# Will this change to a Trainium2 kernel pass its check?

The kernel runs 3 model parts in a row (ditl, mixerb, mamba370) on the 8 cores of one Trainium2 chip. It is written with Tile and Bass and kept as a source tree under src/, which a build step joins into one file. The check builds it, runs it in the instruction-level simulator with the race detector on, and compares the outputs with a reference. The source before the change passes.

## The change

~~~diff
--- a/src/common/owner.py
+++ b/src/common/owner.py
@@ -1,8 +1,8 @@
 from typing import NamedTuple
 from src.common.arena import Buf
 from src.common.pe import accumulate
+from src.common.roles import OWN
 from src.common.types import ALU, BF16, CORES, F32, P
-OWN = P // CORES
 GQ = CORES
 Q = 4
 class Rows(NamedTuple):
--- a/src/common/roles.py
+++ b/src/common/roles.py
@@ -1,16 +1,29 @@
 import numpy as np
 from concourse import bass
-from src.common.types import CORES, F32, P
+from src.common.arena import Buf
+from src.common.types import ALU, BF16, CORES, F32, P
 GROUPS, QUARTERS = 2, 4
+OWN = P // CORES
 ALL = ("core_a", "core_b", "hbm")
 GROUP = "core_a"
 QUARTER = ("core_b", "hbm")
-def load_mask(k):
-    rows = np.zeros((CORES, P, GROUPS), np.float32)
+def bufs(first, last):
+    return [
+        Buf("roles", (GROUPS + OWN,), F32, first, last),
+        Buf("group_ident", (GROUPS, P), BF16, first, last),
+        Buf("own_pick", (GROUPS, GROUPS * OWN), BF16, first, last),
+    ]
+def load(k):
+    table = np.zeros((CORES, P, GROUPS + OWN), np.float32)
     for core in range(CORES):
-        rows[core, :, core // QUARTERS] = 1.0
-    table = k.nc.inline_tensor(rows, name="group_masks")
-    out = k.sb["group_mask"]
-    k.nc.sync.dma_start(out=out[:], in_=table[bass.ds(k.mine, 1), :, :].rearrange("o p g -> (o p) g"))
-    return out
+        table[core, :, core // QUARTERS] = 1.0
+        table[core, core * OWN + np.arange(OWN), GROUPS + np.arange(OWN)] = 1.0
+    rows = k.nc.inline_tensor(table, name="core_roles")
+    return [("roles", rows[bass.ds(k.mine, 1), :, :].rearrange("o p c -> (o p) c"))]
+def matrices(k):
+    nc, sb, roles = k.nc, k.sb, k.sb["roles"]
+    nc.gpsimd.memset(sb["own_pick"][:], 0.0)
+    for g in range(GROUPS):
+        nc.gpsimd.tensor_scalar(sb["group_ident"][:, g, :], k.const.ident[:], roles[:, g : g + 1], None, ALU.mult)
+        nc.gpsimd.tensor_copy(sb["own_pick"][:, g, g * OWN : (g + 1) * OWN], roles[:, GROUPS:])
 
--- a/src/ditl/modulation.py
+++ b/src/ditl/modulation.py
@@ -1,5 +1,7 @@
 from src.common.owner import OWN, Q
 from src.common.pe import fold_bias
+from src.common.project import OWNED, WIDTH
+from src.common.roles import GROUPS
 from src.common.types import ACT, ALU, CORES, P
 from src.ditl.config import HALVES, MODS, TILES
 def activate(k, cols):
@@ -52,8 +54,14 @@
     nc, sb = k.nc, k.sb
     for n in ("att", "ff"):
         nc.gpsimd.tensor_tensor(sb[f"ditl_gated_{n}"][:], sb[f"ditl_bias_{n}"][:], sb[f"ditl_gate_{n}"][:], ALU.mult)
-    for half in HALVES:
-        nc.gpsimd.tensor_tensor(sb[f"ditl_x1_{half}"][:], sb[f"ditl_x_own_{half}"][:], sb["ditl_gated_att"][:], ALU.add)
+    for half, first in HALVES.items():
+        bank = k.ps.take((WIDTH,))
+        for g in range(GROUPS):
+            x = sb[f"ditl_x{first // P + g}"]
+            for q in range(Q):
+                out = bank[q * OWNED : (q + 1) * OWNED, :]
+                nc.tensor.matmul(out, lhsT=sb["own_pick"][:, g, :], rhs=x[:, q * WIDTH : (q + 1) * WIDTH], start=g == 0, stop=g == 1)
+        nc.vector.tensor_tensor(sb[f"ditl_x1_{half}"][:], bank[:], sb["ditl_gated_att"][:], ALU.add)
 def shift(k, cols):
     fold_bias(k, k.sb["ditl_up_bias"], k.sb["ditl_w_up"], k.sb["ditl_up_shift"], cols["b_up"])
 
--- a/src/ditl/plan.py
+++ b/src/ditl/plan.py
@@ -11,7 +11,7 @@
 OWNED = 2 * owner.OWN
 def bufs(start):
     one = [
-        *(Buf(f"ditl_x{i}", (D,), BF16, start, "ditl_norm") for i in range(4)),
+        *(Buf(f"ditl_x{i}", (D,), BF16, start, "ditl_attn") for i in range(4)),
         Buf("ditl_xhat", (4, D), BF16, "ditl_norm", "ditl_norm"),
         Buf("ditl_w_mod0", (TILES, MODS[0]), BF16, start, "ditl_norm"),
         Buf("ditl_w_mod1", (TILES, MODS[1]), BF16, start, "ditl_attn"),
@@ -44,7 +44,6 @@
             Buf(f"ditl_mix_{half}", (2, P), BF16, "ditl_attn", "ditl_proj"),
             Buf(f"ditl_mixT_{half}", (CORES, OWNED), BF16, "ditl_attn", "ditl_ffn"),
             Buf(f"ditl_mix_in_{half}", (CORES, OWNED), BF16, start, "ditl_ffn"),
-            Buf(f"ditl_x_own_{half}", (256,), BF16, start, "ditl_proj"),
             Buf(f"ditl_x1_{half}", (256,), F32, "ditl_attn", LAST),
             Buf(f"ditl_xhat1_{half}", (256,), BF16, "ditl_proj", LAST),
             Buf(f"ditl_h1T_{half}", (TILES, OWNED), BF16, "ditl_proj", LAST),
@@ -72,8 +71,6 @@
     bias = k.ins["ditl_b_mod"][my_mods(k, step)].rearrange("(o n) -> o n", o=1)
     loads = [(f"ditl_b_mod{step}", [(k.sb[f"ditl_b_mod{step}"][:1, :], bias)])]
     return loads + [(f"ditl_w_mod{step}", tiled(k.ins["ditl_w_mod"][:, my_mods(k, step)]))]
-def own_rows(k, tile):
-    return k.ins["ditl_x"][bass.ds(k.mine * owner.OWN + tile * P, owner.OWN), :]
 def early_loads(k):
     return [(f"ditl_x{i}", k.ins["ditl_x"][i * P : (i + 1) * P, :]) for i in range(4)]
 def qkv_loads(k):
@@ -85,13 +82,6 @@
     wide = lambda view, n: view.to_broadcast([view.shape[0], n, 256])
     loads.append(("ditl_bias_att", [(att[:], wide(chunks["ditl_b_o"], quarter))]))
     loads.append(("ditl_bias_ff", [(ff[g * 64 : (g + 1) * 64, :], wide(chunks["ditl_b_down"], owner.OWN)) for g in range(2)]))
-    for half, first in HALVES.items():
-        tile, parts = k.sb[f"ditl_x_own_{half}"], []
-        for q in range(owner.Q):
-            for g in range(2):
-                at = q * quarter + g * owner.OWN
-                parts.append((tile[at : at + owner.OWN, :], own_rows(k, first // P + g)[:, q * 256 : (q + 1) * 256]))
-        loads.append((f"ditl_x_own_{half}", parts))
     return loads
 def late_loads(k, *names):
     return [(f"ditl_{n}", tiled(k.ins[f"ditl_{n}"])) for n in names]
--- a/src/mamba370/plan.py
+++ b/src/mamba370/plan.py
@@ -17,6 +17,8 @@
         Buf("mamba_rows", (HEADS,), BF16, always, "mamba_in"),
         Buf("mamba_per_head", (3, HEADS), F32, start, "mamba_ssd"),
         Buf("mamba_skip", (2, P), BF16, start, "mamba_ssd"),
+        Buf("mamba_tap_rows", (2 * CHANNELS,), BF16, always, "mamba_in"),
+        Buf("mamba_tap_cols", (4, TAPS), F32, start, "mamba_in"),
         Buf("mamba_taps", (4 * TAPS, P), BF16, start, "mamba_ssd"),
         Buf("mamba_xhat", (2, UNIQUE * P), BF16, "mamba_norm", "mamba_norm"),
         Buf("mamba_hT", (UNIQUE, 256), BF16, "mamba_norm", "mamba_ssd"),
@@ -41,12 +43,11 @@
     ]
 INBOXES = ["mamba_y_in", "mamba_all"]
 def vectors(k):
-    mine, taps = bass.ds(k.mine * CHANNELS, CHANNELS), k.ins["mamba370_taps"]
-    out = {}
-    for j in range(TAPS):
-        out[f"tap{j}v"] = taps[j : j + 1, mine].rearrange("o (n p) -> (o n) p", p=P)
-        out[f"tap{j}pg"] = taps[j : j + 1, INNER:].rearrange("o (n p) -> (o n) p", p=P)
-    return out | {"g_a": rows_of(k.ins["mamba370_g_a"]), "g_o": rows_of(k.ins["mamba370_g_o"])}
+    return {n: rows_of(k.ins[f"mamba370_{n}"]) for n in ("g_a", "g_o")}
+def tap_loads(k):
+    rows, taps = k.sb["mamba_tap_rows"], k.ins["mamba370_taps"]
+    own = bass.ds(k.mine * CHANNELS, CHANNELS)
+    return [("mamba_tap_rows", [(rows[:TAPS, :CHANNELS], taps[:, own]), (rows[:TAPS, CHANNELS:], taps[:, INNER:])])]
 def loads(k):
     w, u = k.sb["mamba_w"], k.ins["mamba370_w_u"]
     own = bass.ds(k.mine * CHANNELS, CHANNELS)
--- a/src/mamba370/weights.py
+++ b/src/mamba370/weights.py
@@ -1,5 +1,5 @@
-from src.common.pe import diagonal, pick
-from src.common.types import ACT, ALU, P
+from src.common.pe import diagonal, pick, transpose
+from src.common.types import ACT, ALU, BF16, P
 from src.mamba370.config import HEAD, HEADS, TAPS, TILES, UNIQUE
 from src.mamba370.plan import ROW_VECTORS
 def fold_gain(k, cols, tiles):
@@ -11,12 +11,14 @@
             nc.vector.scalar_tensor_tensor(eff[:, c, :], w[:, r, :], g[:, r : r + 1], eff[:, c, :], ALU.mult, ALU.add)
 def half_gain(k, cols):
     k.nc.gpsimd.tensor_scalar(k.sb["mamba_half_gain"][:], cols["g_o"], 0.5, None, ALU.mult)
-def taps(k, cols):
-    d = k.sb["mamba_taps"]
-    for j in range(TAPS):
-        for i in range(4):
-            col = cols[f"tap{j}v"][:, i : i + 1] if i < 2 else cols[f"tap{j}pg"][:, i - 2 : i - 1]
-            diagonal(k, d[:, 4 * i + j, :], col, 0.5)
+def taps(k):
+    rows, cols, bank = k.sb["mamba_tap_rows"], k.sb["mamba_tap_cols"], k.ps.take((4, TAPS), BF16)
+    for i in range(4):
+        transpose(k, bank[:, i, :], rows[:TAPS, i * P : (i + 1) * P])
+    k.nc.vector.tensor_copy(cols[:], bank[:])
+    for i in range(4):
+        for j in range(TAPS):
+            diagonal(k, k.sb["mamba_taps"][:, 4 * i + j, :], cols[:, i, j : j + 1], 0.5)
 def heads(k):
     nc, out, bank = k.nc, k.sb["mamba_per_head"], k.ps.take((3, HEADS))
     nc.scalar.preload_act_table_set("natural_log_exp_and_others")
--- a/src/schedule.py
+++ b/src/schedule.py
@@ -1,15 +1,12 @@
 from contextlib import ExitStack
 from concourse import mybir
-from src.common import consts, layout
-from src.common.arena import Buf
+from src.common import consts, layout, roles
 from src.common.columns import Columns
 from src.common.columns import bufs as column_bufs
 from src.common.exchange import Link
 from src.common.kernel import Kernel
 from src.common.pe import warm
-from src.common.roles import load_mask
 from src.common.stream import Stream
-from src.common.types import BF16, F32, P
 from src.ditl import ffn, modulation, norm_in, proj, qkv
 from src.ditl import plan as ditl
 from src.ditl.attention import Attention
@@ -25,9 +22,8 @@
 BY_HAND = {mybir.EngineType.PE, mybir.EngineType.Activation, mybir.EngineType.DVE, mybir.EngineType.Pool}
 def plan():
     first, last = STAGES[0], STAGES[-1]
-    roles = [Buf("group_mask", (2,), F32, first, last), Buf("group_ident", (2, P), BF16, first, last)]
-    late = column_bufs("late", 60, "ditl_norm", "ditl_ffn", last)
-    shared = [*consts.bufs(first, last), *layout.bufs(first, last), *roles, *late]
+    late = column_bufs("late", 44, "ditl_mod", "ditl_ffn", last)
+    shared = [*consts.bufs(first, last), *layout.bufs(first, last), *roles.bufs(first, last), *late]
     return [*shared, *ditl.bufs(first), *mixer.bufs(first, ("ditl_attn", "ditl_proj")), *mamba.bufs(first, "ditl_ffn")]
 def run(tc, ins, outs):
     with ExitStack() as stack:
@@ -42,20 +38,22 @@
         first_layer(k, cols)
         second_layer(k)
         third_layer(k)
-def small_loads(k):
+def small_loads(k, part):
+    if part == 0:
+        k.late = Columns(k, "late", mixer.vectors(k.ins) | mamba.vectors(k))
+        k.stream.feed(k.late.loads, k.nc.scalar)
+        return
     for name in ("mixerb_bias_rows", "mamba_rows"):
         k.nc.gpsimd.memset(k.sb[name][:], 0.0)
-    k.stream.feed(ditl.small_loads(k))
-    k.mask = load_mask(k)
-    k.late = Columns(k, "late", mixer.vectors(k.ins) | mamba.vectors(k))
-    k.stream.feed(mixer.row_loads(k, "mixerb_bias_rows", [k.ins[n] for n in mixer.BIASES]))
-    k.stream.feed(mixer.row_loads(k, "mamba_rows", [k.ins[f"mamba370_{n}"] for n in mamba.ROW_VECTORS]))
-    k.stream.feed(k.late.loads)
+    k.stream.feed(ditl.small_loads(k), k.nc.scalar)
+    k.stream.feed(mixer.row_loads(k, "mixerb_bias_rows", [k.ins[n] for n in mixer.BIASES]), k.nc.scalar)
+    k.stream.feed(mixer.row_loads(k, "mamba_rows", [k.ins[f"mamba370_{n}"] for n in mamba.ROW_VECTORS]), k.nc.scalar)
 def first_layer(k, cols):
     at = k.sb.enter
     at("ditl_mod")
     cols.turn()
     modulation.activate(k, cols)
+    small_loads(k, 0)
     at("ditl_norm")
     banks = norm_in.banks(k)
     warm(k, 4)
@@ -67,14 +65,16 @@
         norm_in.rows(k, t)
         norm_in.turn(k, t, banks)
         warm(k, 3)
+    small_loads(k, 1)
     qkv.prepare(k)
     k.lay = layout.Layout(k)
     modulation.selectors(k)
+    roles.matrices(k)
     warm(k, 6)
     modulation.first_norm(k)
     k.stream.feed(ditl.mod_loads(k, 1))
+    k.stream.feed(roles.load(k) + mamba.tap_loads(k))
     k.stream.feed(ditl.late_loads(k, "w_o", "w_up", "w_down"))
-    small_loads(k)
     norm_in.modulate(k, banks)
     at("ditl_qkv")
     qkv.keys(k, cols)
@@ -127,8 +127,6 @@
         mlps["crit"].down(2 * g + 1, "v")
         mlps["crit"].send(g)
     k.late.turn()
-    for g in range(2):
-        k.nc.vector.tensor_scalar(k.sb["group_ident"][:, g, :], k.const.ident[:], k.mask[:, g : g + 1], None, consts.ALU.mult)
     ends["rest"].product()
     ends["rest"].sum()
     token.column_sums(k, 0)
@@ -146,7 +144,7 @@
     ffn.Mlp(k, "crit").store(HALVES["crit"])
     at("mixerb_channel0")
     channel.norm(k, 0, banks, late, lambda: warm(k, 8))
-    channel.mlp_part(k, 0, lambda: weights.taps(k, late))
+    channel.mlp_part(k, 0, lambda: weights.taps(k))
     rest.up(0)
     k.end.residual()
     token.column_sums(k, 1)
~~~

## Review

The diff adds roles.matrices and roles.load, calls the first ahead of the feed of the second in src/schedule.py, splits small_loads, and rebuilds the residual input with own_pick matmuls. What order do the stages and emissions of src/schedule.py have around these places?

~~~text
$ cat -n src/schedule.py | sed -n '1,80p'
1	from contextlib import ExitStack
2	from concourse import mybir
3	from src.common import consts, layout
4	from src.common.arena import Buf
5	from src.common.columns import Columns
6	from src.common.columns import bufs as column_bufs
7	from src.common.exchange import Link
8	from src.common.kernel import Kernel
9	from src.common.pe import warm
10	from src.common.roles import load_mask
11	from src.common.stream import Stream
12	from src.common.types import BF16, F32, P
13	from src.ditl import ffn, modulation, norm_in, proj, qkv
14	from src.ditl import plan as ditl
15	from src.ditl.attention import Attention
16	from src.ditl.config import FFN, HALVES
17	from src.mamba370 import in_proj, out_proj, ssd, weights
18	from src.mamba370 import norm_in as mamba_norm
19	from src.mamba370 import plan as mamba
20	from src.mixerb import channel, token
21	from src.mixerb import plan as mixer
22	from src.mixerb import rows as mixer_rows
23	STAGES = ["start", *ditl.STAGES, *mixer.STAGES, *mamba.STAGES, "end"]
24	SENDS = 26
25	BY_HAND = {mybir.EngineType.PE, mybir.EngineType.Activation, mybir.EngineType.DVE, mybir.EngineType.Pool}
26	def plan():
27	    first, last = STAGES[0], STAGES[-1]
28	    roles = [Buf("group_mask", (2,), F32, first, last), Buf("group_ident", (2, P), BF16, first, last)]
29	    late = column_bufs("late", 60, "ditl_norm", "ditl_ffn", last)
30	    shared = [*consts.bufs(first, last), *layout.bufs(first, last), *roles, *late]
31	    return [*shared, *ditl.bufs(first), *mixer.bufs(first, ("ditl_attn", "ditl_proj")), *mamba.bufs(first, "ditl_ffn")]
32	def run(tc, ins, outs):
33	    with ExitStack() as stack:
34	        k = Kernel(tc, ins, outs, stack, plan(), STAGES)
35	        k.link = Link(k, stack, [*ditl.INBOXES, *mixer.INBOXES, *mamba.INBOXES], SENDS)
36	        stack.enter_context(tc.manual_schedule(engines=BY_HAND))
37	        k.const, k.stream = consts.Consts(k), Stream(k)
38	        cols = Columns(k, "ditl", ditl.vectors(k))
39	        k.stream.feed(cols.loads, k.nc.scalar)
40	        k.stream.feed(ditl.mod_loads(k, 0))
41	        k.stream.feed(ditl.early_loads(k))
42	        first_layer(k, cols)
43	        second_layer(k)
44	        third_layer(k)
45	def small_loads(k):
46	    for name in ("mixerb_bias_rows", "mamba_rows"):
47	        k.nc.gpsimd.memset(k.sb[name][:], 0.0)
48	    k.stream.feed(ditl.small_loads(k))
49	    k.mask = load_mask(k)
50	    k.late = Columns(k, "late", mixer.vectors(k.ins) | mamba.vectors(k))
51	    k.stream.feed(mixer.row_loads(k, "mixerb_bias_rows", [k.ins[n] for n in mixer.BIASES]))
52	    k.stream.feed(mixer.row_loads(k, "mamba_rows", [k.ins[f"mamba370_{n}"] for n in mamba.ROW_VECTORS]))
53	    k.stream.feed(k.late.loads)
54	def first_layer(k, cols):
55	    at = k.sb.enter
56	    at("ditl_mod")
57	    cols.turn()
58	    modulation.activate(k, cols)
59	    at("ditl_norm")
60	    banks = norm_in.banks(k)
61	    warm(k, 4)
62	    mod = modulation.product(k, 0)
63	    modulation.send(k, 0, mod)
64	    k.stream.feed(ditl.qkv_loads(k), behind=k.link.last_send)
65	    warm(k, 6)
66	    for t in range(4):
67	        norm_in.rows(k, t)
68	        norm_in.turn(k, t, banks)
69	        warm(k, 3)
70	    qkv.prepare(k)
71	    k.lay = layout.Layout(k)
72	    modulation.selectors(k)
73	    warm(k, 6)
74	    modulation.first_norm(k)
75	    k.stream.feed(ditl.mod_loads(k, 1))
76	    k.stream.feed(ditl.late_loads(k, "w_o", "w_up", "w_down"))
77	    small_loads(k)
78	    norm_in.modulate(k, banks)
79	    at("ditl_qkv")
80	    qkv.keys(k, cols)
~~~

The lines show the order: modulation.selectors at line 72, then mod_loads at 75; the diff puts roles.matrices after 72 and the feed of roles.load after 75. Open hazards: roles read by gpsimd before its load, memory of late columns and tap rows, the banks of the own_pick matmuls, partition offsets, scalar queue order. Does Stream.feed emit its transfers at the call?

~~~text
$ cat -n src/common/stream.py | sed -n '1,60p'
1	from src.common.order import hold
2	from src.common.types import P
3	RING = 28
4	LOADED = 16
5	def tiled(tensor):
6	    return tensor.rearrange("(n p) m -> p n m", p=P)
7	class Stream:
8	    def __init__(self, k):
9	        self.k, self.at = k, 0
10	        self.ring = [k.tc.alloc_semaphore(f"stream{i}") for i in range(RING)]
11	    def _turn(self):
12	        self.at += 1
13	        return self.ring[(self.at - 1) % RING]
14	    def feed(self, loads, queue=None, behind=None):
15	        queue = queue or self.k.nc.sync
16	        for name, src in loads:
17	            tile, done, sem = self.k.sb[name], {}, self._turn()
18	            parts = src if isinstance(src, list) else [(tile[:], src)]
19	            with self.k.tc.tile_critical(name=f"load_{name}", done=done) as section:
20	                for out, view in parts:
21	                    queue.dma_start(out=out, in_=view).then_inc(sem, LOADED)
22	                done[sem, LOADED * len(parts)] = [tile[:]]
23	            if behind is not None:
24	                hold(self.k, section, behind, "the send before is through")
~~~

How does the arena place buffers, and what does an access to a buffer whose load comes later get?

~~~text
$ cat -n src/common/arena.py | sed -n '1,80p'
1	from typing import NamedTuple
2	from src.common.types import P, SIZE
3	ROOM = 196 * 1024
4	class Buf(NamedTuple):
5	    name: str
6	    shape: tuple
7	    dtype: object
8	    first: str
9	    last: str
10	    @property
11	    def bytes(self):
12	        n = SIZE[self.dtype]
13	        for d in self.shape:
14	            n *= d
15	        return -(-n // 64) * 64
16	def pack(bufs, stages):
17	    when = {s: i for i, s in enumerate(stages)}
18	    span = {b.name: (when[b.first], when[b.last]) for b in bufs}
19	    placed, at = [], {}
20	    for b in sorted(bufs, key=lambda b: (span[b.name][0] - span[b.name][1], span[b.name][0], -b.bytes)):
21	        lo, hi = span[b.name]
22	        assert lo <= hi, b
23	        busy = sorted((at[o.name], at[o.name] + o.bytes) for o in placed if span[o.name][0] <= hi and lo <= span[o.name][1])
24	        spot = 0
25	        for start, end in busy:
26	            if spot + b.bytes <= start:
27	                break
28	            spot = max(spot, end)
29	        at[b.name] = spot
30	        placed.append(b)
31	    top = max(at[b.name] + b.bytes for b in bufs)
32	    assert top <= ROOM, f"the plan needs {top} bytes of a partition"
33	    return at
34	class Arena:
35	    def __init__(self, pool, bufs, stages):
36	        self.pool = pool
37	        self.bufs = {b.name: b for b in bufs}
38	        assert len(self.bufs) == len(bufs), "two buffers share a name"
39	        self.at = pack(bufs, stages)
40	        self.tiles = {}
41	        self.when = {s: i for i, s in enumerate(stages)}
42	        self.now = 0
43	    def enter(self, stage):
44	        assert self.when[stage] >= self.now, f"{stage} comes too late"
45	        self.now = self.when[stage]
46	    def __getitem__(self, name):
47	        b = self.bufs[name]
48	        assert self.when[b.first] <= self.now <= self.when[b.last], f"{name} is not planned for stage {self.now}"
49	        if name not in self.tiles:
50	            self.tiles[name] = self.pool.tile([P, *b.shape], b.dtype, name=name, tag=name, offset=self.at[name])
51	        return self.tiles[name]
~~~

Stream.feed emits its transfers at the call, with one of the 28 ring semaphores per load and a promised count of 16 per part; the arena returns the same tile, without a wait, for any planned stage. So roles.matrices is emitted before the writer of roles. What do the libraries do with a read of a tile that nothing wrote before?

~~~text
$ grep -rnE 'uninit|unwritten|never written|not written|before.*writ|undefined read|read.*before' lib/concourse
(library or docs, not printed)
~~~

The earlier lines do not show what an early read meets. Which pages of docs/ describe unwritten memory, the order of emission and the done counts of a critical section?

~~~text
$ grep -rnE 'uninit|unwritten|never written|not written|done=|emission order|program order|garbage' docs
(library or docs, not printed)
~~~

The grep in lib/ pointed to an uninitialised-read switch at lib/concourse/timeline_sim.py line 176; the one in docs/ to done at docs/trainium-docs/programming-models/02-tile.md lines 118 to 160 and to the matmul group check in 02-psum.md line 169. What orders accesses before a section with done, against its own transfer?

~~~text
$ cat -n docs/trainium-docs/programming-models/02-tile.md | sed -n '116,166p'
(library or docs, not printed)
~~~

Which lines of the simulator, of Tile's sources and of the Rust stubs carry a check of uninitialised reads?

~~~text
$ grep -rnE '(raise|assert|Error|def|:).*([Uu]ninitiali[sz]ed.?[Rr]ead|no writer|read of .*(tile|memory)|has not been written|nothing (has )?w)' lib/concourse
(library or docs, not printed)
~~~

The gpsimd readers of roles stand in roles.matrices, as the diff shows; of the functions called around it, selectors and first_norm stand in modulation.py. What do product, selectors, first_norm and the residual function access, and does anything there hold the roles access back?

~~~text
$ cat -n src/ditl/modulation.py | sed -n '1,62p'
1	from src.common.owner import OWN, Q
2	from src.common.pe import fold_bias
3	from src.common.types import ACT, ALU, CORES, P
4	from src.ditl.config import HALVES, MODS, TILES
5	def activate(k, cols):
6	    nc, cond = k.nc, cols["cond"]
7	    th, twice = k.small(TILES, "tanh"), k.small(TILES, "twice")
8	    nc.scalar.activation(th[:], cond, ACT.Tanh, scale=0.5)
9	    nc.vector.scalar_tensor_tensor(twice[:], th[:], 1.0, cond, ALU.add, ALU.mult)
10	    nc.vector.tensor_scalar(k.sb["ditl_act"][:], twice[:], 0.5, None, ALU.mult)
11	def product(k, step):
12	    bank, n = k.ps.take((MODS[step],)), MODS[step]
13	    for c in range(TILES):
14	        k.nc.tensor.matmul(bank[:1, :n], lhsT=k.sb["ditl_act"][:, c : c + 1], rhs=k.sb[f"ditl_w_mod{step}"][:, c, :], start=c == 0, stop=c == TILES - 1)
15	    return bank
16	def send(k, step, bank):
17	    out = k.sb[f"ditl_mod_out{step}"]
18	    k.nc.vector.tensor_tensor(out[:1, :], bank[:1, :], k.sb[f"ditl_b_mod{step}"][:1, :], ALU.add)
19	    pattern, sizes = ("R o (p c) -> S (o p) R c", {"p": 32}) if step == 0 else ("R o c -> S (R o) c", {})
20	    k.link.gather(k.sb[f"ditl_mod{step}"][: 32 if step == 0 else CORES], out[:1, :], pattern, **sizes)
21	def first_norm(k):
22	    nc, sb = k.nc, k.sb
23	    both, inbox = sb["ditl_norm0"], sb["ditl_mod0"]
24	    for r in range(4):
25	        k.landed = nc.vector.tensor_copy(both[32 * r : 32 * (r + 1), :, :], inbox[:32, r::4, :])
26	    nc.vector.tensor_scalar(both[:, 1, :], both[:, 1, :], 1.0, None, ALU.add)
27	def selectors(k):
28	    sel, ident = k.sb["ditl_select"], k.const.ident
29	    k.nc.gpsimd.memset(sel[:CORES], 0.0)
30	    for i, gate in enumerate((0, 3)):
31	        for q in range(Q):
32	            row = 2 * gate + q // 2
33	            order = ("b (q g t) -> b g q t", "b (g q t) -> b g q t")[i]
34	            out = sel[:CORES, i, q % 2, :].rearrange(order, g=2, q=Q)[:, :, q, :]
35	            wide = ident[:CORES, row : row + 1].unsqueeze(2).to_broadcast([CORES, 2, OWN])
36	            k.nc.gpsimd.tensor_copy(out, wide)
37	def spread(k):
38	    nc, sb, rows = k.nc, k.sb, k.sb["ditl_mod1"]
39	    for i, n in enumerate(("att", "ff")):
40	        bank = k.ps.take((256,))
41	        for half in range(2):
42	            part = rows[:CORES, half * 256 : (half + 1) * 256]
43	            nc.tensor.matmul(bank[:], lhsT=sb["ditl_select"][:CORES, i, half, :], rhs=part, start=half == 0, stop=half == 1)
44	        nc.scalar.copy(sb[f"ditl_gate_{n}"][:], bank[:])
45	    bank = k.ps.take((4, 4))
46	    for c in range(4):
47	        nc.tensor.matmul(bank[:, c, :], lhsT=rows[:CORES, c * P : (c + 1) * P], rhs=k.const.ident[:CORES, 2:6], start=True, stop=True)
48	    both = bank[:].rearrange("p c (i h) -> p i h c", i=2)
49	    nc.scalar.copy(sb["ditl_up_shift"][:].rearrange("p (h c) -> p h c", h=2), both[:, 0])
50	    nc.vector.tensor_scalar(sb["ditl_gain1"][:].rearrange("p (h c) -> p h c", h=2), both[:, 1], 1.0, None, ALU.add)
51	def residuals(k):
52	    nc, sb = k.nc, k.sb
53	    for n in ("att", "ff"):
54	        nc.gpsimd.tensor_tensor(sb[f"ditl_gated_{n}"][:], sb[f"ditl_bias_{n}"][:], sb[f"ditl_gate_{n}"][:], ALU.mult)
55	    for half in HALVES:
56	        nc.gpsimd.tensor_tensor(sb[f"ditl_x1_{half}"][:], sb[f"ditl_x_own_{half}"][:], sb["ditl_gated_att"][:], ALU.add)
57	def shift(k, cols):
58	    fold_bias(k, k.sb["ditl_up_bias"], k.sb["ditl_w_up"], k.sb["ditl_up_shift"], cols["b_up"])
~~~

Nothing in modulation.py lines 21 to 36 loads roles or holds it back; the Tile page says that, in a section with done=, Tile has a body instruction wait until preceding work on its own tensors is through, and has code after the section, where it depends on how the body used a tile listed there, wait for that tile's value. A reader of roles emitted before the section is not such later code. Do the plan's sizes fit ROOM, and does late fit 44? What are the sizes and spans in src/ditl/plan.py?

~~~text
$ cat -n src/ditl/plan.py | sed -n '1,80p'
1	from concourse import bass
2	from src.common import owner
3	from src.common.arena import Buf
4	from src.common.columns import bufs as column_bufs
5	from src.common.columns import rows_of
6	from src.common.stream import tiled
7	from src.common.types import BF16, CORES, F32, P
8	from src.ditl.config import D, FFN, HALVES, HEAD, HEADS, HIDDEN, MODS, ROWS, TILES
9	STAGES = ["ditl_mod", "ditl_norm", "ditl_qkv", "ditl_attn", "ditl_proj", "ditl_ffn"]
10	LAST = "mamba_out"
11	OWNED = 2 * owner.OWN
12	def bufs(start):
13	    one = [
14	        *(Buf(f"ditl_x{i}", (D,), BF16, start, "ditl_norm") for i in range(4)),
15	        Buf("ditl_xhat", (4, D), BF16, "ditl_norm", "ditl_norm"),
16	        Buf("ditl_w_mod0", (TILES, MODS[0]), BF16, start, "ditl_norm"),
17	        Buf("ditl_w_mod1", (TILES, MODS[1]), BF16, start, "ditl_attn"),
18	        *(Buf(f"ditl_b_mod{i}", (n,), BF16, start, "ditl_attn") for i, n in enumerate(MODS)),
19	        *column_bufs("ditl", 15, start, "ditl_mod", LAST),
20	        Buf("ditl_act", (TILES,), BF16, "ditl_mod", "ditl_attn"),
21	        *(Buf(f"ditl_mod_out{i}", (n,), (F32, BF16)[i], "ditl_mod", "ditl_attn") for i, n in enumerate(MODS)),
22	        Buf("ditl_mod0", (CORES, TILES), F32, start, "ditl_norm"),
23	        Buf("ditl_mod1", (MODS[1],), BF16, start, "ditl_attn"),
24	        Buf("ditl_norm0", (2, TILES), F32, "ditl_norm", "ditl_norm"),
25	        Buf("ditl_gain1", (TILES,), F32, "ditl_attn", LAST),
26	        Buf("ditl_select", (2, 2, P), BF16, start, "ditl_proj"),
27	        *(Buf(f"ditl_gate_{n}", (256,), F32, "ditl_attn", LAST) for n in ("att", "ff")),
28	        *(Buf(f"ditl_bias_{n}", (256,), BF16, start, LAST) for n in ("att", "ff")),
29	        *(Buf(f"ditl_gated_{n}", (256,), F32, "ditl_attn", LAST) for n in ("att", "ff")),
30	        Buf("ditl_up_shift", (TILES,), BF16, "ditl_attn", "ditl_ffn"),
31	        Buf("ditl_up_bias", (HIDDEN // P,), F32, "ditl_attn", LAST),
32	        *(Buf(f"ditl_w_{n}", (TILES, P), BF16, start, "ditl_attn") for n in "qkv"),
33	        Buf("ditl_hT", (TILES, ROWS), BF16, "ditl_norm", "ditl_attn"),
34	        Buf("ditl_qT", (HEADS, ROWS), BF16, start, "ditl_proj"),
35	        Buf("ditl_kT", (ROWS,), BF16, "ditl_qkv", "ditl_proj"),
36	        Buf("ditl_v", (HEADS, 4, HEAD + 2), BF16, start, "ditl_proj"),
37	        Buf("ditl_w_o", (TILES, D), BF16, start, "ditl_ffn"),
38	        Buf("ditl_w_up", (TILES, HIDDEN), BF16, start, "mixerb_channel1"),
39	        Buf("ditl_w_down", (HIDDEN // P, D), BF16, start, "mixerb_channel1"),
40	    ]
41	    for half in HALVES:
42	        one += [
43	            Buf(f"ditl_pT_{half}", (HEADS, 4, 256), BF16, "ditl_attn", "ditl_proj"),
44	            Buf(f"ditl_mix_{half}", (2, P), BF16, "ditl_attn", "ditl_proj"),
45	            Buf(f"ditl_mixT_{half}", (CORES, OWNED), BF16, "ditl_attn", "ditl_ffn"),
46	            Buf(f"ditl_mix_in_{half}", (CORES, OWNED), BF16, start, "ditl_ffn"),
47	            Buf(f"ditl_x_own_{half}", (256,), BF16, start, "ditl_proj"),
48	            Buf(f"ditl_x1_{half}", (256,), F32, "ditl_attn", LAST),
49	            Buf(f"ditl_xhat1_{half}", (256,), BF16, "ditl_proj", LAST),
50	            Buf(f"ditl_h1T_{half}", (TILES, OWNED), BF16, "ditl_proj", LAST),
51	            Buf(f"ditl_h1T_all_{half}", (CORES, TILES, OWNED), BF16, start, "mixerb_channel1"),
52	            Buf(f"ditl_hid_{half}", (HIDDEN // P, 256), BF16, "ditl_ffn", LAST),
53	            Buf(f"ditl_x1_sums_{half}", (256,), F32, "ditl_proj", LAST),
54	            *owner.bufs(FFN[half], start, "ditl_ffn", {"crit": "mixerb_token0", "rest": LAST}[half]),
55	        ]
56	    return one + [Buf("ditl_stat", (2,), F32, "ditl_ffn", "end"), Buf("ditl_stats", (CORES, 2), F32, start, "end")]
57	INBOXES = ["ditl_mod0", "ditl_mod1", "ditl_stats"]
58	for h in HALVES:
59	    INBOXES += [f"ditl_mix_in_{h}", f"ditl_h1T_all_{h}", *owner.inboxes(FFN[h])]
60	def my_mods(k, i):
61	    return bass.ds(k.mine * MODS[i] + i * 2 * D, MODS[i])
62	def vectors(k):
63	    ins = k.ins
64	    return {
65	        "cond": ins["ditl_cond"].rearrange("o (n p) -> (o n) p", p=P),
66	        "b_q": rows_of(ins["ditl_b_q"]),
67	        "b_k": rows_of(ins["ditl_b_k"]),
68	        "b_v": rows_of(ins["ditl_b_v"]),
69	        "b_up": rows_of(ins["ditl_b_up"]),
70	    }
71	def mod_loads(k, step):
72	    bias = k.ins["ditl_b_mod"][my_mods(k, step)].rearrange("(o n) -> o n", o=1)
73	    loads = [(f"ditl_b_mod{step}", [(k.sb[f"ditl_b_mod{step}"][:1, :], bias)])]
74	    return loads + [(f"ditl_w_mod{step}", tiled(k.ins["ditl_w_mod"][:, my_mods(k, step)]))]
75	def own_rows(k, tile):
76	    return k.ins["ditl_x"][bass.ds(k.mine * owner.OWN + tile * P, owner.OWN), :]
77	def early_loads(k):
78	    return [(f"ditl_x{i}", k.ins["ditl_x"][i * P : (i + 1) * P, :]) for i in range(4)]
79	def qkv_loads(k):
80	    return [(f"ditl_w_{n}", k.ins[f"ditl_w_{n}"].rearrange("(p c) n -> p c n", c=TILES)) for n in "kqv"]
~~~

The uninitialised-read switch is so far known by its name in timeline_sim.py and the Rust stub. For the capacity question: how does src/common/columns.py size its rows for late, and what do Columns.loads and turn assert?

~~~text
$ grep -rnE . src/common/columns.py
1:from src.common.arena import Buf
2:from src.common.pe import transpose
3:from src.common.types import BF16, F32, P
4:def bufs(name, count, load, first, last):
5:    return [Buf(f"{name}_rows", (P,), BF16, load, first), Buf(f"{name}_cols", (count,), F32, first, last)]
6:class Columns:
7:    def __init__(self, k, name, vectors):
8:        self.k, self.name, self.at, row, loads = k, name, {}, 0, []
9:        self.rows = k.sb[f"{name}_rows"]
10:        for key, view in vectors.items():
11:            n = view.shape[0]
12:            loads.append((self.rows[row : row + n, :], view))
13:            self.at[key] = (row, row + n)
14:            row += n
15:        self.count, self.loads = row, [(f"{name}_rows", loads)]
16:    def turn(self):
17:        k, n = self.k, self.count
18:        self.cols = k.sb[f"{self.name}_cols"]
19:        bank = k.ps.take((P,), BF16)
20:        transpose(k, bank[:, :n], self.rows[:n, :])
21:        k.nc.vector.tensor_copy(self.cols[:, :n], bank[:, :n])
22:    def __getitem__(self, key):
23:        lo, hi = self.at[key]
24:        return self.cols[:, lo:hi]
25:def rows_of(vector):
26:    return vector.rearrange("(n p) -> n p", p=P)
~~~

OWNED and WIDTH in project, and the places where the roles tiles or masks are used, decide the imports and the new residual. Which lines of src/ define WIDTH and OWNED, import roles or owner, and read group_ident or k.mask?

~~~text
$ grep -rnE '^(OWNED|WIDTH|OWN)|common.(roles|owner|project)|group_ident|group_mask|k\.mask|residuals\(|ditl_x1_|CoreSim|def take' src
src/ditl/proj.py:3:from src.common.project import project, to_sums
src/ditl/proj.py:37:        k.nc.vector.tensor_tensor(k.sb[f"ditl_x1_sums_{self.half}"][:], bank[:], k.sb["ditl_gated_ff"][:], ALU.add)
src/ditl/config.py:1:from src.common.owner import Rows
src/ditl/config.py:2:from src.common.roles import ALL
src/ditl/plan.py:11:OWNED = 2 * owner.OWN
src/ditl/plan.py:48:            Buf(f"ditl_x1_{half}", (256,), F32, "ditl_attn", LAST),
src/ditl/plan.py:53:            Buf(f"ditl_x1_sums_{half}", (256,), F32, "ditl_proj", LAST),
src/ditl/attention.py:3:from src.common.owner import OWN
src/ditl/ffn.py:28:        last.tensor_tensor(own[:], k.sb[f"ditl_x1_sums_{self.half}"][:], gated[:], ALU.add)
src/ditl/modulation.py:1:from src.common.owner import OWN, Q
src/ditl/modulation.py:51:def residuals(k):
src/ditl/modulation.py:56:        nc.gpsimd.tensor_tensor(sb[f"ditl_x1_{half}"][:], sb[f"ditl_x_own_{half}"][:], sb["ditl_gated_att"][:], ALU.add)
src/mixerb/config.py:1:from src.common.owner import Rows
src/mixerb/config.py:2:from src.common.roles import GROUP, QUARTER
src/mixerb/token.py:2:from src.common.roles import GROUPS
src/mixerb/token.py:34:        mine = [(sb["group_ident"][:, g, :], x[:, g, part]) for g in range(GROUPS)]
src/schedule.py:10:from src.common.roles import load_mask
src/schedule.py:28:    roles = [Buf("group_mask", (2,), F32, first, last), Buf("group_ident", (2, P), BF16, first, last)]
src/schedule.py:49:    k.mask = load_mask(k)
src/schedule.py:105:    modulation.residuals(k)
src/schedule.py:131:        k.nc.vector.tensor_scalar(k.sb["group_ident"][:, g, :], k.const.ident[:], k.mask[:, g : g + 1], None, consts.ALU.mult)
src/common/owner.py:5:OWN = P // CORES
src/common/banks.py:6:    def take(self, shape, dtype=F32):
src/common/project.py:1:from src.common.owner import Q
src/common/project.py:3:WIDTH = 256
src/common/project.py:4:OWNED = P // Q
src/common/layout.py:2:from src.common.owner import GQ, OWN, Q
src/common/roles.py:12:    table = k.nc.inline_tensor(rows, name="group_masks")
src/common/roles.py:13:    out = k.sb["group_mask"]
src/mamba370/config.py:1:from src.common.roles import ALL
src/mamba370/config.py:11:WIDTH = 772
src/mamba370/plan.py:4:from src.common.project import OWNED
src/mamba370/plan.py:5:from src.common.project import WIDTH as WIDTH_OUT
src/mamba370/ssd.py:1:from src.common.owner import OWN
src/mamba370/out_proj.py:2:from src.common.owner import OWN, Q
src/mamba370/out_proj.py:3:from src.common.project import OWNED, from_sums, project
~~~

The rule for the early read is still to be pinned. Which lines of the interpreter in lib/ set check_uninitialized_reads?

~~~text
$ grep -rnE 'check_uninitialized_reads|uninit' lib/concourse/bass_interp.py
(nothing)
~~~

The interpreter grep found no such name in bass_interp.py, so the switch is known from timeline_sim.py line 176 and the Rust stub alone. src/common/project.py lines 3 and 4 define WIDTH and OWNED. Still open: total memory against ROOM, stage of residuals, reuse of the 28 ring semaphores with the scalar queue. Does the early reader of roles make the run fail?

## Verdict

1. The change replaces group_mask by the tile roles and moves the making of group_ident from src/schedule.py line 131, far behind the load at line 49, into roles.matrices.
2. Before, k.mask was loaded at line 49, so Tile saw the writer first and ordered the vector reads after it.
3. Now roles.matrices is emitted after modulation.selectors (line 72), while roles.load is fed after mod_loads (line 75). Stream.feed (src/common/stream.py lines 14 to 22) emits the transfer at the call, and Arena.__getitem__ (src/common/arena.py lines 47 to 51) adds no wait. In a section with done=, Tile has a body instruction wait until preceding work on its own tensors is through, and has code after the section, where it depends on how the body used a tile listed there, wait for that tile's value; gpsimd tensor_scalar and tensor_copy are earlier readers, so they wait for no write of roles. This weighs most: gpsimd reads unwritten SBUF.
4. own_pick matmuls: each 32-partition slice has start at g 0 and stop at g 1, one group per slice; ditl_x tiles are planned to ditl_attn. The stage of residuals (line 105) was not read.
5. The buffer late_rows starts at ditl_mod, where it is loaded, and late_cols at ditl_ffn; 60 minus 16 tap rows gives 44.
6. Open: the total of the plan against ROOM, and reuse of the 28 ring semaphores with scalar transfers; both are likely harmless.
7. The result is likely an uninitialised read of roles.

Forecast: bad read.

## The check

~~~text
tile_stack_ditl_mixerb_mamba370.py: 40 modules, 1474 lines
E   concourse.bass_interp.WorkerFailure: Worker process crashed during simulation: 1 (exit code 1), 2 (exit code 1), 4 (exit code 1), 5 (exit code 1), 6 (exit code 1), 7 (exit code 1)
E   Worker 1 raised RuntimeError: Attempt to read data for sbuf tensor roles_427 (id: 91) accessed memory that's uninitialized [len(self.mem_ids) = 271]
E   caused by RuntimeError: in instruction I-431: OpDebugInfo(OpDebugInfoData { op_name: None, tensorizer_id: None, filename: Some("tile_stack_ditl_mixerb_mamba370.py"), lineno: Some(127), bass_funcname: Some("common_roles__matrices"), kernel_name: Some("test_tile_stack_ditl_mixerb_mamba370:timed_kernel"), 
E   (The other workers' errors are in this exception's `raised`, and on stderr.)
1 failed
~~~

## Finding the cause

The run stops in roles.matrices at a read of uninitialised bytes of roles, as weighed. src/ now holds the changed kernel. Where do the feed of roles.load, roles.matrices, modulation.residuals and the later stages stand in the changed src/schedule.py?

~~~text
$ cat -n src/schedule.py | sed -n '50,125p'
50	    k.stream.feed(mixer.row_loads(k, "mamba_rows", [k.ins[f"mamba370_{n}"] for n in mamba.ROW_VECTORS]), k.nc.scalar)
51	def first_layer(k, cols):
52	    at = k.sb.enter
53	    at("ditl_mod")
54	    cols.turn()
55	    modulation.activate(k, cols)
56	    small_loads(k, 0)
57	    at("ditl_norm")
58	    banks = norm_in.banks(k)
59	    warm(k, 4)
60	    mod = modulation.product(k, 0)
61	    modulation.send(k, 0, mod)
62	    k.stream.feed(ditl.qkv_loads(k), behind=k.link.last_send)
63	    warm(k, 6)
64	    for t in range(4):
65	        norm_in.rows(k, t)
66	        norm_in.turn(k, t, banks)
67	        warm(k, 3)
68	    small_loads(k, 1)
69	    qkv.prepare(k)
70	    k.lay = layout.Layout(k)
71	    modulation.selectors(k)
72	    roles.matrices(k)
73	    warm(k, 6)
74	    modulation.first_norm(k)
75	    k.stream.feed(ditl.mod_loads(k, 1))
76	    k.stream.feed(roles.load(k) + mamba.tap_loads(k))
77	    k.stream.feed(ditl.late_loads(k, "w_o", "w_up", "w_down"))
78	    norm_in.modulate(k, banks)
79	    at("ditl_qkv")
80	    qkv.keys(k, cols)
81	    qkv.queries(k, cols, "crit", "v")
82	    at("ditl_attn")
83	    crit, rest = Attention(k, "crit"), Attention(k, "rest")
84	    crit.scores(0)
85	    crit.scores(1)
86	    qkv.values(k)
87	    crit.maxima(0)
88	    crit.maxima(1)
89	    qkv.queries(k, cols, "rest", "a")
90	    crit.weights(0)
91	    crit.weights(1)
92	    mod = modulation.product(k, 1)
93	    crit.values(0)
94	    modulation.send(k, 1, mod)
95	    crit.values(1)
96	    crit.turn("v", cols["b_v"])
97	    proj.send(k, "crit")
98	    k.stream.feed(mixer.loads(k, 0)[:-1], behind=k.link.last_send)
99	    rest.scores(0)
100	    rest.scores(1)
101	    rest.maxima(0)
102	    rest.weights(0)
103	    rest.maxima(1)
104	    modulation.spread(k)
105	    modulation.residuals(k)
106	    rest.weights(1)
107	    at("ditl_proj")
108	    ends = {half: proj.Finish(k, half) for half in HALVES}
109	    ends["crit"].product()
110	    ends["crit"].sum()
111	    ends["crit"].norm()
112	    ends["crit"].turn()
113	    k.stream.feed(mixer.loads(k, 0)[-1:] + mixer.loads(k, 1)[:-1], behind=k.link.last_send)
114	    ends["crit"].residual()
115	    rest.values(0)
116	    rest.values(1)
117	    rest.turn("a", cols["b_v"])
118	    modulation.shift(k, cols)
119	    warm(k, 2)
120	    at("ditl_ffn")
121	    mlps = {half: ffn.Mlp(k, half) for half in HALVES}
122	    for f in range(4):
123	        mlps["crit"].up(f)
124	    proj.send(k, "rest", k.landed)
125	    for g in range(2):
~~~

On where the matrices may go: which lines of src/ read or write roles, own_pick and group_ident, and which emit on gpsimd?

~~~text
$ grep -rnE '"roles"|own_pick|group_ident|gpsimd' src
src/ditl/ffn.py:27:        last = nc.vector if self.half == "crit" else nc.gpsimd
src/ditl/qkv.py:9:        nc.gpsimd.memset(q[HALF[1 - h], h, :], 0.0)
src/ditl/qkv.py:10:        nc.gpsimd.memset(v[:, h, :, HEAD:], 1.0)
src/ditl/modulation.py:31:    k.nc.gpsimd.memset(sel[:CORES], 0.0)
src/ditl/modulation.py:38:            k.nc.gpsimd.tensor_copy(out, wide)
src/ditl/modulation.py:56:        nc.gpsimd.tensor_tensor(sb[f"ditl_gated_{n}"][:], sb[f"ditl_bias_{n}"][:], sb[f"ditl_gate_{n}"][:], ALU.mult)
src/ditl/modulation.py:63:                nc.tensor.matmul(out, lhsT=sb["own_pick"][:, g, :], rhs=x[:, q * WIDTH : (q + 1) * WIDTH], start=g == 0, stop=g == 1)
src/mixerb/rows.py:24:    nc.gpsimd.tensor_tensor(sb["mixerb_stat1"][:, 1:2], m[:, 0:1], k.const.half[:, :1], ALU.pow)
src/mixerb/token.py:10:    nc.gpsimd.memset(chosen[:], 0.0)
src/mixerb/token.py:11:    nc.gpsimd.memset(chosen[:, row : row + 1], 1.0)
src/mixerb/token.py:34:        mine = [(sb["group_ident"][:, g, :], x[:, g, part]) for g in range(GROUPS)]
src/schedule.py:47:        k.nc.gpsimd.memset(k.sb[name][:], 0.0)
src/common/norm.py:17:    nc.gpsimd.tensor_tensor(out, shifted[:rows, :], k.const.half[:rows, :n], ALU.pow)
src/common/norm.py:23:    nc.gpsimd.tensor_tensor(out[:], negated[:], rstd[:], ALU.mult)
src/common/owner.py:57:    k.nc.gpsimd.tensor_tensor(out, var[:], k.const.half[:, :1], ALU.pow)
src/common/project.py:16:    k.nc.gpsimd.tensor_copy(high[:], x)
src/common/project.py:17:    k.nc.gpsimd.tensor_sub(low[:], x, high[:])
src/common/consts.py:27:        nc.gpsimd.affine_select(out=self.ident32[:], in_=self.ones32[:], pattern=[[-1, P]], compare_op=ALU.is_equal, fill=0.0, base=0, channel_multiplier=1)
src/common/consts.py:40:                nc.gpsimd.tensor_copy(self.decay_pick[:64, h, :], wide) if row == h else nc.gpsimd.tensor_tensor(
src/common/consts.py:43:        nc.gpsimd.memset(self.upto[:], 1.0)
src/common/consts.py:44:        nc.gpsimd.memset(self.mask[:], 0.0)
src/common/consts.py:45:        nc.gpsimd.memset(raw[:], 0.0)
src/common/consts.py:47:        nc.gpsimd.affine_select(out=low[:], in_=self.ones32[:], fill=0.0, **keep)
src/common/consts.py:48:        nc.gpsimd.affine_select(out=raw[:], in_=raw[:], fill=MASKED, **keep)
src/common/consts.py:49:        nc.gpsimd.tensor_copy(self.upto[:, :P], low[:])
src/common/consts.py:51:            nc.gpsimd.tensor_copy(self.mask[:, block * P : (block + 1) * P], raw[:])
src/common/layout.py:21:            nc.gpsimd.memset(t[:], 0.0)
src/common/layout.py:29:        nc.gpsimd.tensor_copy(self.all[:].rearrange("p (b c) -> p b c", c=STEP)[:, :, :OWN], spread(0, GQ))
src/common/layout.py:33:            nc.gpsimd.tensor_copy(blocks[:, :, :OWN], spread(1 + g, Q))
src/common/layout.py:35:            nc.gpsimd.tensor_scalar(self.average4[:, half].rearrange("p (q t) -> p q t", t=OWN), spread(1 + g, Q), 0.25, None, ALU.mult)
src/common/layout.py:36:            nc.gpsimd.tensor_copy(self.to_sums[:, half], ident.rearrange("p (q g t) -> p g q t", g=2, t=OWN)[:, g])
src/common/layout.py:37:            nc.gpsimd.tensor_copy(self.from_sums[:].rearrange("p (q g t) -> p g q t", g=2, t=OWN)[:, g], ident[:, half])
src/common/layout.py:41:        nc.gpsimd.tensor_scalar(self.average_rows[:].rearrange("p (q r) -> p q r", q=Q), wide, 0.25, None, ALU.mult)
src/common/layout.py:44:        nc.gpsimd.tensor_scalar(third[:], last[:], -4.0 / 3.0, 4.0 / 3.0, ALU.mult, ALU.add)
src/common/layout.py:45:        nc.gpsimd.tensor_scalar(self.average3[:], self.average4[:], third[:], None, ALU.mult)
src/common/roles.py:12:        Buf("roles", (GROUPS + OWN,), F32, first, last),
src/common/roles.py:13:        Buf("group_ident", (GROUPS, P), BF16, first, last),
src/common/roles.py:14:        Buf("own_pick", (GROUPS, GROUPS * OWN), BF16, first, last),
src/common/roles.py:22:    return [("roles", rows[bass.ds(k.mine, 1), :, :].rearrange("o p c -> (o p) c"))]
src/common/roles.py:24:    nc, sb, roles = k.nc, k.sb, k.sb["roles"]
(47 lines in all)
~~~

The changed src/schedule.py calls roles.matrices at line 72 and feeds roles.load at line 76; own_pick is read in residuals, called at line 105, and group_ident in src/mixerb/token.py line 34. Does the run get past roles.matrices when the call stands behind the feeds of lines 75 to 77?

The message names the tile roles, read uninitialised by an instruction of common_roles__matrices. The change put roles.matrices(k) at src/schedule.py line 72 and the feed of roles.load(k) at line 76. Stream.feed creates the transfer when it is called, and Arena.__getitem__ adds no wait. The gpsimd tensor_scalar and tensor_copy of matrices therefore come before the sole writer in the emitted order and get no wait for its count; they read SBUF that nothing has written, and the transfer is ordered behind them instead. Line 72 sets it off. The first readers of the products are behind line 77: own_pick in modulation.residuals, called at line 105, and group_ident in src/mixerb/token.py line 34. The call can therefore move behind the feeds.

~~~diff
--- a/src/schedule.py
+++ b/src/schedule.py
@@ -69,12 +69,12 @@
     qkv.prepare(k)
     k.lay = layout.Layout(k)
     modulation.selectors(k)
-    roles.matrices(k)
     warm(k, 6)
     modulation.first_norm(k)
     k.stream.feed(ditl.mod_loads(k, 1))
     k.stream.feed(roles.load(k) + mamba.tap_loads(k))
     k.stream.feed(ditl.late_loads(k, "w_o", "w_up", "w_down"))
+    roles.matrices(k)
     norm_in.modulate(k, banks)
     at("ditl_qkv")
     qkv.keys(k, cols)
~~~

The gpsimd reads of roles now wait for the count of its transfer, so the uninitialised read should go away. The check likely passes; the reuse of the 28 ring semaphores by scalar transfers and the new PSUM bank in residuals are the parts whose order was not read in full.

~~~text
tile_stack_ditl_mixerb_mamba370.py: 40 modules, 1474 lines
Relative error of output 0 in the simulator: 2.487e-03
Relative error of output 1 in the simulator: 4.958e-03
Relative error of output 2 in the simulator: 6.605e-03
1 passed
~~~

The fix was run again with one part left out at a time (lines of the changed kernel):
- src/schedule.py:72: needed; without it: E   concourse.bass_interp.WorkerFailure: Worker process crashed during simulation: 3 (exit code 1), 4 (exit code 1), 6 (exit code 1), 7 (exit code 1), 8 (exit code 1)
- src/schedule.py:78: needed; without it: E   AssertionError: Releasing unallocated Tile BassTileRelease(name='I-2489', opcode='TileRelease', engine=EngineType.SP, debug=OpDebugInfo(op_name=None, tensorizer_id=None, filename='

## Why

In src/schedule.py the change called roles.matrices at line 72 and fed roles.load at line 76. Stream.feed creates the transfer when it is called, so the gpsimd instructions of matrices that read the tile roles were emitted ahead of the transfer that fills it, and had no earlier write of roles to wait for. The run of the changed kernel stopped in common_roles__matrices at a read of uninitialized memory of roles. With only that call moved behind the feeds, the check passed.

In these runs, the kernel failed where the readers of the role table were emitted ahead of its load, and it passed where the load was emitted first, as for group_mask in the source before the change and for roles in the version that passed.

Read before the verdict: src/schedule.py:1-80, src/common/stream.py:1-60, src/common/arena.py:1-80, docs/trainium-docs/programming-models/02-tile.md:116-166, src/ditl/modulation.py:1-62, src/ditl/plan.py:1-80.
